# Will this change to a Trainium2 kernel pass its check?

The kernel runs 3 model parts in a row (ast, sdxl, stablelm) on the 8 cores of one Trainium2 chip. It is written with Tile and Bass and kept as a source tree under src/, which a build step joins into one file. The check builds it, runs it in the instruction-level simulator with the race detector on, and compares the outputs with a reference. The source before the change passes.

## The change

~~~diff
--- a/src/ast/layer.py
+++ b/src/ast/layer.py
@@ -4,7 +4,7 @@
 from src.common.attend import attend
 from src.common.consts import clear_qk, zero_row
 from src.common.dims import CORES, OWN
-def run(k, p, fillers, constants, sdxl, after_share):
+def run(k, p, warm, constants, sdxl):
     nc = k.nc
     clear_qk(k, p.Q, p.K, p.V)
     loaded = k.loaded("x", nc.vector)
@@ -14,13 +14,13 @@
     p.cols.turn(k.arena.banks[0])
     for i in range(LAYERS):
         x = p.x_in if i == 0 else p.x
-        qkv(k, p, i, x, pieces, fillers.pop(0))
+        qkv(k, p, i, x, pieces, warm)
         p.ones = zero_row(k, p.Q)
         attend(k, p, HEADS, window=31, filler=constants if i == 1 else None)
         if i == 1:
             sdxl.load_wide(k, ("b_o",))
         pieces = out(k, p, i)
-        pieces = mlp(k, p, i, pieces, i == LAYERS - 1, fillers.pop(0), *after_share if i == 1 else ())
+        pieces = mlp(k, p, i, pieces, i == LAYERS - 1, warm)
     return pieces
 def gather(k, p, y0_all):
     k.dve.wait(k.nc.gpsimd, p.x_mark)
--- a/src/ast/mlp.py
+++ b/src/ast/mlp.py
@@ -1,7 +1,7 @@
 from src.ast.config import CHUNKS, EPS, OWN_BLOCKS, PIECES
 from src.common.dims import ALU, OWN
 from src.common.mlp import Mlp, Norm, biased, hidden, share
-def mlp(k, p, i, pieces, last, filler, after_share=lambda: None):
+def mlp(k, p, i, pieces, last, filler):
     cols = p.cols
     norm = Norm(CHUNKS, EPS, lambda c: cols.get(("g_m", i), c), lambda c: cols.get(("b_m", i), c), on_act=2, groups=(((0, 1), "pair"),))
     c = Mlp(
@@ -16,7 +16,6 @@
         window=27,
     )
     share(k, p, norm, p.x, pieces, filler)
-    after_share()
     xb_mark = biased(k, p, c)
     hidden(k, p, c)
     sibling(k, p, i)
--- a/src/common/arena.py
+++ b/src/common/arena.py
@@ -47,7 +47,7 @@
     Vc=(35840, 3840),
     sdxl_hT=(57600, 3840),
     mem=(62208, 4096),
-    memT=(51968, 4096),
+    memT=(49920, 4096),
     q2=(21760, 3840),
     PTc=(39680, 3840),
     mix_tok=(27904, 2560),
--- a/src/schedule.py
+++ b/src/schedule.py
@@ -32,12 +32,6 @@
         identity(k)
         k.norm.start(k)
         memory.constants(k, s)
-        def keys_values():
-            memory.keys(k, s)
-            memory.values(k, s)
-        def turn_memory():
-            memory.turn(k, s)
-            k.warm(7, k.arena.banks[5])
         def warm():
             k.warm(14, k.arena.banks[5])
         def constants():
@@ -49,7 +43,7 @@
             q.cols.load(nc.sync)
             q.load_angles(k)
         a.more_loads = more_loads
-        pieces = ast.run(k, a, [warm, warm, turn_memory, keys_values], constants, s, [lambda: memory.send(k, s)])
+        pieces = ast.run(k, a, warm, constants, s)
     with section(k, "sdxl_attention", apart=(y0_all,), late=lambda: hand_over(k, y0_all, "y0", ranks=(0,))):
         pieces = sdxl.attention(k, s, a.y0, pieces, a.x_mark, lambda: ast.gather(k, a, y0_all))
     store(tc, outs[0], y0_all)
@@ -68,13 +62,9 @@
         store(tc, outs[2][first : first + n, :], rows)
     print("loads outside the windows:", k.stream.late)
 def stream_order(k, a, s, q):
-    items, early = a.items(k), s.early_items(k)
-    def before(name, new):
-        at = [e.name for e in items].index(name)
-        items[at:at] = new
-    before("ast1_k", early[:1])
-    before("ast1_up0", early[1:])
-    return items + sdxl_plan.weights(k) + lm_plan.weights(k)
+    weights = sdxl_plan.weights(k)
+    at = [e.name for e in weights].index("sdxl_o0")
+    return a.items(k) + weights[:at] + s.memory_items(k) + weights[at:] + lm_plan.weights(k)
 def store(tc, out, src):
     for arm in tc.SwitchCoreId([mybir.EngineType.SP]):
         if rank_of(arm) == 0:
--- a/src/sdxl/cross_attention.py
+++ b/src/sdxl/cross_attention.py
@@ -2,6 +2,7 @@
 from src.common.norm import layer_norm
 from src.common.proj import block_T
 from src.common.residual import project
+from src.sdxl import memory
 from src.sdxl.config import CHUNKS, EPS, MEM, PIECES
 GROUPS = ((0, 4), (4, 4), (8, 2))
 V_COLS = HEAD + 1
@@ -9,8 +10,10 @@
     nc, cols = k.nc, p.cols
     sources = [(p.x[:, a:z], tally, mark) for a, z, tally, mark in pieces]
     g, b = (lambda c: cols.get("g_c", c)), (lambda c: cols.get("b_c", c))
-    warm = lambda: k.warm(14, k.arena.banks[5])
-    for tally, mark in layer_norm(k, p.x, sources, EPS, CHUNKS, g, b, k.arena.banks[6:8], on_act=3, filler=warm):
+    filler = lambda: memory.keys_values(k, p)
+    ready = layer_norm(k, p.x, sources, EPS, CHUNKS, g, b, k.arena.banks[6:8], on_act=3, filler=filler)
+    memory.send(k, p)
+    for tally, mark in ready:
         tally.wait(nc.tensor, mark)
     for half, bank in enumerate(k.arena.banks[0:2]):
         w = k.stream.use(f"sdxl_cq{half}")
--- a/src/sdxl/layer.py
+++ b/src/sdxl/layer.py
@@ -11,7 +11,7 @@
     qkv(k, p, y0, pieces)
     p.ones = zero_row(k, p.Q)
     gather()
-    attend(k, p, HEADS, window=52)
+    attend(k, p, HEADS, window=66)
     p.load_wide(k, ("b_co", "b_down"))
     memory.clear_q2(k, p)
     return out(k, p, y0)
--- a/src/sdxl/memory.py
+++ b/src/sdxl/memory.py
@@ -15,9 +15,8 @@
         k.pool.wait(nc.gpsimd, k.pool.at)
         k.pool.tick(nc.gpsimd.memset(p.q2[rows, :, side, :], 0.0))
 def turn(k, p):
-    nc, banks, sums = k.nc, k.arena.banks, k.exchange.sent("sums")
+    nc, banks = k.nc, k.arena.banks
     k.loaded("mem", nc.tensor)
-    sums.wait(nc.scalar, sums.at)
     for h in range(2):
         bank = banks[4 + h]
         bank.claim(nc.tensor)
@@ -30,6 +29,10 @@
         k.act.tick(nc.scalar.copy(dst, out.rearrange("p (c m) -> p c m", c=8)))
         bank.give(k.act)
     p.memT_mark = k.act.at
+def keys_values(k, p):
+    turn(k, p)
+    keys(k, p)
+    values(k, p)
 def keys(k, p):
     nc, bank = k.nc, k.arena.banks[4]
     w = k.stream.use("sdxl_ck")
--- a/src/sdxl/plan.py
+++ b/src/sdxl/plan.py
@@ -58,7 +58,7 @@
     def columns(self, k):
         parts = [(key, k.ins[f"sdxl_{key}"][:]) for key in COLUMN_KEYS]
         return Columns(k, "sdxl", KEPT + KEPT_PLAN["cols"][0] + 480, parts, SHARED + SHARED_PLAN["scratch"][0] + 256)
-    def early_items(self, k):
+    def memory_items(self, k):
         return [
             Side("mem", lambda: k.side("mem", self.mem[:], k.ins["sdxl_mem"][:, :]), 4096),
             *memory_weights(k),
--- a/src/sdxl/self_attention.py
+++ b/src/sdxl/self_attention.py
@@ -17,7 +17,7 @@
     )
     pieces = pieces + [(0, WIDTH - WRAP, *pieces[-1][2:])]
     share(k, p, norm, y0, pieces, lambda: k.warm(14, k.arena.banks[5]), buffer=p.h_pair, blocks=WRAP // 128)
-    k.stream.window(13, p.got["pair_a"])
+    k.stream.window(26, p.got["pair_a"])
     k.warm(9, k.arena.banks[5])
     for tally, mark in [*p.h_ready, p.got["pair_a"]]:
         tally.wait(k.nc.tensor, mark)
~~~

## Review

The diff moves memT in src/common/arena.py from offset 51968 to 49920 and delays the memory work into cross attention. Which tiles in the arena's table share bytes 49920 to 54016 with memT, and which share the bytes of mem?

~~~text
$ cat -n src/common/arena.py | sed -n '1,80p'
1	from src.common.dims import BANK, BF16, F32, P
2	from src.common.tally import Slot
3	RING = 91 * 1024
4	KEPT = RING
5	KEPT_PLAN = dict(
6	    ident=(0, 256),
7	    cols=(256, 1024),
8	    wide=(1280, 9216),
9	    x=(10496, 5120),
10	    xb=(15616, 5120),
11	    xn=(20736, 2560),
12	    hT=(23296, 1920),
13	    mix_in=(25216, 1920),
14	    stats=(27136, 192),
15	    small=(27328, 64),
16	    nm2=(27392, 64),
17	    nmb=(27456, 64),
18	    recs=(27520, 64),
19	    onehot=(27584, 1024),
20	    nmc=(28608, 64),
21	    nmcT=(28672, 1152),
22	    kvc=(29824, 832),
23	    lm_tables=(30656, 512),
24	    lm_cos=(31168, 672),
25	    lm_sin=(31840, 672),
26	    lm_masks=(32512, 512),
27	    idle=(33024, 1024),
28	    lm_shift=(34048, 32),
29	    lm_bias=(34080, 32),
30	)
31	KEPT_BYTES = 34112
32	SHARED = KEPT + KEPT_BYTES
33	SHARED_PLAN = dict(
34	    qT=(0, 1920),
35	    kT=(1920, 1920),
36	    v=(3840, 2560),
37	    Q=(6400, 3840),
38	    K=(10240, 4608),
39	    V=(14848, 3840),
40	    PT0=(18688, 4608),
41	    PT1=(23296, 4608),
42	    mixT=(27904, 2304),
43	    mixn0=(30208, 384),
44	    mixn1=(30592, 384),
45	    scratch=(30976, 2304),
46	    KTc=(33280, 2560),
47	    Vc=(35840, 3840),
48	    sdxl_hT=(57600, 3840),
49	    mem=(62208, 4096),
50	    memT=(51968, 4096),
51	    q2=(21760, 3840),
52	    PTc=(39680, 3840),
53	    mix_tok=(27904, 2560),
54	    hT_all=(49920, 7680),
55	    sdxl_part=(21760, 7680),
56	    ast_hT=(39680, 2304),
57	    ast_hid=(41984, 4608),
58	    ast_part=(46592, 1536),
59	    ast_sums=(48128, 1536),
60	    sums_in=(39680, 10240),
61	    hid=(57600, 7680),
62	    act0=(65280, 768),
63	    act1=(66048, 768),
64	    lm_hT=(0, 7680),
65	    lm_xres=(12288, 1536),
66	    lm_mix_all=(13824, 10240),
67	    lm_q=(24064, 1344),
68	    lm_k=(25408, 1344),
69	    lm_t0=(26752, 1344),
70	    lm_t1=(28096, 1344),
71	    lm_spun0=(29440, 1344),
72	    lm_spun1=(30784, 1344),
73	    lm_Q=(32128, 2688),
74	    lm_K=(34816, 2688),
75	    lm_PT0=(37504, 1920),
76	    lm_PT1=(39424, 1920),
77	    lm_V=(41344, 1600),
78	    lm_mix=(42944, 1536),
79	    lm_mixT=(44480, 1280),
80	    lm_vT=(45760, 1344),
~~~

The table still has memT at 51968; the diff puts it at 49920 to 54016, inside hT_all (49920, 7680), with sums_in ending at 49920; mem (62208, 4096) shares bytes with hid, act0 and act1. Hunk src/sdxl/memory.py drops the wait on sums: what do turn, keys, values and send write, wait for and use as banks?

~~~text
$ cat -n src/sdxl/memory.py | sed -n '1,80p'
1	from src.common.dims import BF16, HEAD, P
2	from src.sdxl.config import CHUNKS, MEM, MEM_CHUNKS, OWN_KV
3	def constants(k, p):
4	    nc = k.nc
5	    def pool(emit):
6	        k.pool.wait(nc.gpsimd, k.pool.at)
7	        k.pool.tick(emit())
8	    pool(lambda: nc.gpsimd.memset(p.Vc[:, :, HEAD], 1.0))
9	    pool(lambda: nc.gpsimd.memset(p.nmcT[:], 0.0))
10	    pool(lambda: nc.gpsimd.tensor_copy(p.onehot[:], k.ident[:, 0:4].unsqueeze(2).to_broadcast([P, 4, P])))
11	def clear_q2(k, p):
12	    nc = k.nc
13	    k.pe.wait(nc.gpsimd, k.pe.at)
14	    for side, rows in ((0, slice(HEAD, P)), (1, slice(0, HEAD))):
15	        k.pool.wait(nc.gpsimd, k.pool.at)
16	        k.pool.tick(nc.gpsimd.memset(p.q2[rows, :, side, :], 0.0))
17	def turn(k, p):
18	    nc, banks, sums = k.nc, k.arena.banks, k.exchange.sent("sums")
19	    k.loaded("mem", nc.tensor)
20	    sums.wait(nc.scalar, sums.at)
21	    for h in range(2):
22	        bank = banks[4 + h]
23	        bank.claim(nc.tensor)
24	        out = bank.ap.bitcast(BF16)
25	        for j in range(8):
26	            c = 8 * h + j
27	            ins = nc.tensor.transpose(out[:, j * P : (j + 1) * P], p.mem[:, c * P : (c + 1) * P], k.ident[:])
28	        k.pe.wait(nc.scalar, k.pe.tick(ins))
29	        dst = p.memT[:, 8 * h : 8 * h + 8, :]
30	        k.act.tick(nc.scalar.copy(dst, out.rearrange("p (c m) -> p c m", c=8)))
31	        bank.give(k.act)
32	    p.memT_mark = k.act.at
33	def keys(k, p):
34	    nc, bank = k.nc, k.arena.banks[4]
35	    w = k.stream.use("sdxl_ck")
36	    k.act.wait(nc.tensor, p.memT_mark)
37	    bank.claim(nc.tensor)
38	    for rows, col in ((P, 0), (OWN_KV - P, P)):
39	        for c in range(MEM_CHUNKS):
40	            ins = nc.tensor.matmul(
41	                bank.ap[:rows, col : col + MEM], lhsT=w[:, c, col : col + rows], rhs=p.memT[:, c, :], start=c == 0, stop=c == MEM_CHUNKS - 1
42	            )
43	    m = k.pe.tick(ins)
44	    k.stream.release("sdxl_ck", m)
45	    k.pe.wait(nc.scalar, m)
46	    k.act.tick(nc.scalar.copy(p.k_own[:, 0, :], bank.ap[:, :MEM]))
47	    k.act.tick(nc.scalar.copy(p.k_own[: OWN_KV - P, 1, :], bank.ap[: OWN_KV - P, MEM : 2 * MEM]))
48	    bank.give(k.act)
49	def values(k, p):
50	    nc, bank = k.nc, k.arena.banks[5]
51	    w = k.stream.use("sdxl_cv")
52	    bank.claim(nc.tensor)
53	    for c in range(MEM_CHUNKS):
54	        ins = nc.tensor.matmul(bank.ap[:, :OWN_KV], lhsT=p.memT[:, c, :], rhs=w[:, c, :], start=c == 0, stop=c == MEM_CHUNKS - 1)
55	    m = k.pe.tick(ins)
56	    k.stream.release("sdxl_cv", m)
57	    k.pe.wait(nc.scalar, m)
58	    k.act.tick(nc.scalar.copy(p.v_own[:], bank.ap[:, :OWN_KV]))
59	    bank.give(k.act)
60	    p.v_own_mark = k.act.at
61	def send(k, p):
62	    k.act.wait(k.nc.gpsimd, p.v_own_mark)
63	    k.exchange.send("memory", lambda me, to: key_moves(p, me) + value_moves(p, me))
64	    p.got["memory"] = k.exchange.got("memory", 8)
65	def cuts(start, count, *steps):
66	    edges = {0, count}
67	    for origin, step in steps:
68	        edges |= {e for e in range(1, count) if (start + e - origin) % step == 0}
69	    edges = sorted(edges)
70	    return [(a, b - a) for a, b in zip(edges, edges[1:])]
71	def key_moves(p, me):
72	    out, first = [], OWN_KV * me
73	    for s, n in cuts(first, OWN_KV, (0, P), (first, P)):
74	        g = first + s
75	        out.append((p.k_own[s % P : s % P + n, s // P, :], p.KTc[g % P : g % P + n, g // P, :]))
76	    return out
77	def value_moves(p, me):
78	    out, first = [], OWN_KV * me
79	    for s, n in cuts(first, OWN_KV, (0, HEAD)):
80	        head, e = divmod(first + s, HEAD)
~~~

The arena table puts KTc at 33280 and Vc at 35840, with PTc nearby. The hunk in src/sdxl/cross_attention.py puts keys_values in the filler and send after layer_norm: which tiles, banks, ring pieces and received parts does the rest of this file use, and in what order?

~~~text
$ cat -n src/sdxl/cross_attention.py | sed -n '1,80p'
1	from src.common.dims import ACTF, ALU, AXIS, BF16, HEAD, OWN, P, SCALE
2	from src.common.norm import layer_norm
3	from src.common.proj import block_T
4	from src.common.residual import project
5	from src.sdxl.config import CHUNKS, EPS, MEM, PIECES
6	GROUPS = ((0, 4), (4, 4), (8, 2))
7	V_COLS = HEAD + 1
8	def queries(k, p, pieces):
9	    nc, cols = k.nc, p.cols
10	    sources = [(p.x[:, a:z], tally, mark) for a, z, tally, mark in pieces]
11	    g, b = (lambda c: cols.get("g_c", c)), (lambda c: cols.get("b_c", c))
12	    warm = lambda: k.warm(14, k.arena.banks[5])
13	    for tally, mark in layer_norm(k, p.x, sources, EPS, CHUNKS, g, b, k.arena.banks[6:8], on_act=3, filler=warm):
14	        tally.wait(nc.tensor, mark)
15	    for half, bank in enumerate(k.arena.banks[0:2]):
16	        w = k.stream.use(f"sdxl_cq{half}")
17	        bank.claim(nc.tensor)
18	        for j in range(5):
19	            ins = block_T(k, bank.ap[:, j * OWN : (j + 1) * OWN], w, j * P, k.norm.hT, CHUNKS)
20	        m = k.pe.tick(ins)
21	        k.stream.release(f"sdxl_cq{half}", m)
22	        k.pe.wait(nc.vector, m)
23	        src = bank.ap[:, : 5 * OWN].rearrange("p (j n) -> p j n", j=5)
24	        for side, rows in enumerate((slice(0, HEAD), slice(HEAD, P))):
25	            k.dve.tick(nc.vector.tensor_copy(p.q2[rows, 5 * half : 5 * half + 5, side, :], src[rows]))
26	        bank.give(k.dve)
27	    k.norm.hT_free = [(k.pe, k.pe.at)]
28	    k.dve.wait(nc.tensor, k.dve.at)
29	def scores(k, p, n):
30	    nc = k.nc
31	    bank = k.arena.banks[n % 2]
32	    bank.claim(nc.tensor)
33	    for j in range(4):
34	        pair, side = 2 * n + j // 2, j % 2
35	        ins = nc.tensor.matmul(bank.ap[:OWN, j * MEM : (j + 1) * MEM], lhsT=p.q2[:, pair, side, :], rhs=p.KTc[:, pair, :], start=True, stop=True)
36	    k.pe.wait(nc.vector, k.pe.tick(ins))
37	    src = bank.ap[:OWN].rearrange("t (j m) -> t j m", j=4)
38	    k.dve.tick(nc.vector.tensor_reduce(p.nmc[:, 4 * n : 4 * n + 4], src, axis=AXIS.X, op=ALU.max, negate=True))
39	    bank.give(k.dve)
40	    return k.dve.at
41	def maxima(k, p, g, mark):
42	    nc, bank = k.nc, k.arena.banks[7]
43	    first, count = GROUPS[g]
44	    k.dve.wait(nc.tensor, mark)
45	    bank.claim(nc.tensor)
46	    out = bank.ap.bitcast(BF16)[:count, : 2 * OWN]
47	    for side in range(2):
48	        src = p.nmc[:, 2 * first + side : 2 * (first + count) : 2]
49	        ins = nc.tensor.transpose(out[:, side * OWN : (side + 1) * OWN], src, k.ident[:OWN, :OWN])
50	    k.pe.wait(nc.scalar, k.pe.tick(ins))
51	    k.act.tick(nc.scalar.copy(p.nmcT[:count, g, :], out))
52	    bank.give(k.act)
53	    return k.act.at
54	def probs(k, p, g, mark):
55	    nc = k.nc
56	    first, count = GROUPS[g]
57	    k.act.wait(nc.tensor, mark)
58	    marks = []
59	    for half in range(count // 2):
60	        bank = k.arena.banks[2 + half]
61	        bank.claim(nc.tensor)
62	        for j in range(2):
63	            pair = first + 2 * half + j
64	            out = bank.ap[:, j * 2 * OWN : (j + 1) * 2 * OWN]
65	            nc.tensor.matmul(out, lhsT=p.KTc[:, pair, :], rhs=p.q2[:, pair].rearrange("p s n -> p (s n)"), start=True, stop=False)
66	            ins = nc.tensor.matmul(out, lhsT=p.onehot[:, pair - first, :], rhs=p.nmcT[:, g, :], start=False, stop=True)
67	        k.pe.wait(nc.scalar, k.pe.tick(ins))
68	        dst = p.PTc[:, 2 * first + 4 * half : 2 * first + 4 * half + 4, :].rearrange("p h n -> p (h n)")
69	        marks.append(k.act.tick(nc.scalar.activation(dst, bank.ap[:, : 4 * OWN], ACTF.Exp, scale=SCALE)))
70	        bank.give(k.act)
71	    return marks
72	def values(k, p, g, marks):
73	    nc = k.nc
74	    first, count = GROUPS[g]
75	    for half in range(count // 2):
76	        bank = k.arena.banks[4 + half]
77	        k.act.wait(nc.tensor, marks[half])
78	        bank.claim(nc.tensor)
79	        heads = slice(2 * first + 4 * half, 2 * first + 4 * half + 4)
80	        for j in range(4):
~~~

Cross attention reads KTc in scores and probs; turn claims banks 4 and 5, queries banks 0 and 1 and layer_norm banks 6 and 7. Still open: memT against hT_all, mem against hid, and when KTc and Vc are received. In lines 80 onward, where are the waits on got memory and who calls queries?

~~~text
$ cat -n src/sdxl/cross_attention.py | sed -n '80,130p'
80	        for j in range(4):
81	            h = heads.start + j
82	            ins = nc.tensor.matmul(bank.ap[:OWN, j * V_COLS : (j + 1) * V_COLS], lhsT=p.PTc[:, h, :], rhs=p.Vc[:, h, :V_COLS], start=True, stop=True)
83	        k.pe.wait(nc.vector, k.pe.tick(ins))
84	        src = bank.ap[:OWN, : 4 * V_COLS].rearrange("t (j e) -> t j e", j=4)
85	        rec = p.rec[:, heads]
86	        k.dve.wait(nc.vector, k.dve.tick(nc.vector.reciprocal(rec, src[:, :, HEAD])))
87	        wide = rec.unsqueeze(2).to_broadcast([OWN, 4, HEAD])
88	        k.dve.tick(nc.vector.tensor_tensor(p.mix_tok[:, heads, :], src[:, :, :HEAD], wide, op=ALU.mult))
89	        bank.give(k.dve)
90	    return k.dve.at
91	def turn(k, p, g, mark):
92	    nc, bank = k.nc, k.arena.banks[6]
93	    first, count = GROUPS[g]
94	    k.dve.wait(nc.tensor, mark)
95	    bank.claim(nc.tensor)
96	    out = bank.ap.bitcast(BF16)
97	    for j in range(count):
98	        src = p.mix_tok[:, 2 * (first + j) : 2 * (first + j) + 2, :].rearrange("t h e -> t (h e)")
99	        ins = nc.tensor.transpose(out[:, j * OWN : (j + 1) * OWN], src, k.ident[:OWN, :OWN])
100	    k.pe.wait(nc.scalar, k.pe.tick(ins))
101	    src = out[:, : count * OWN].rearrange("e (j t) -> e j t", j=count)
102	    k.act.tick(nc.scalar.copy(p.mix_in[:, first : first + count, :], src))
103	    bank.give(k.act)
104	def cross(k, p, pieces):
105	    nc = k.nc
106	    k.pool.wait(nc.tensor, k.pool.at)
107	    queries(k, p, pieces)
108	    tally, mark = p.got["memory"]
109	    tally.wait(nc.tensor, mark)
110	    k.exchange.sent("mix").wait(nc.vector, k.exchange.sent("mix").at)
111	    k.pe.wait(nc.scalar, k.pe.at)
112	    def warm(n):
113	        k.warm(n, k.arena.banks[5])
114	    marks = [scores(k, p, 0), scores(k, p, 1)]
115	    warm(3)
116	    marks += [scores(k, p, 2), scores(k, p, 3)]
117	    rows = [maxima(k, p, 0, marks[1])]
118	    marks.append(scores(k, p, 4))
119	    warm(2)
120	    done = [probs(k, p, 0, rows[0])]
121	    rows.append(maxima(k, p, 1, marks[3]))
122	    rows.append(maxima(k, p, 2, marks[4]))
123	    warm(2)
124	    done.append(probs(k, p, 1, rows[1]))
125	    m = values(k, p, 0, done[0])
126	    done.append(probs(k, p, 2, rows[2]))
127	    warm(2)
128	    turn(k, p, 0, m)
129	    m = values(k, p, 1, done[1])
130	    turn(k, p, 1, m)
~~~

From the table and memory.py: the hazards named are memT over hT_all, mem over hid, act0 and act1, k_own and v_own over unknown neighbours, and the exchange count of memory. Which lines of src/ place or use these tiles, and where do got, sent and send stand for each exchange?

~~~text
$ grep -rnE 'hT_all|sums_in|sdxl_part|k_own|v_own|memT|p\.mem\b|self\.mem\b|"mem"|h_pair|exchange\.(send|sent|got)' src
src/sdxl/self_attention.py:19:    share(k, p, norm, y0, pieces, lambda: k.warm(14, k.arena.banks[5]), buffer=p.h_pair, blocks=WRAP // 128)
src/sdxl/layer.py:22:    k.exchange.send("y1", lambda me, to: [(p.y1[:, :], y1_all[me * OWN : (me + 1) * OWN, :])] if to == 0 else [])
src/sdxl/layer.py:23:    k.exchange.got("y1", CORES)
src/sdxl/mlp.py:61:    moves = [(p.part[q : q + n, chunk, :], p.sums_in[row : row + n, slot, :]) for row, n, chunk, q in runs]
src/sdxl/mlp.py:62:    k.exchange.send("sums", lambda me, to: moves, distances=(slot,), ends=lambda d: f"sums{d}")
src/sdxl/mlp.py:77:            rhs = p.sums_in[:, slot, part] if slot else p.part[:OWN, 0, part]
src/sdxl/plan.py:32:        self.h_pair, self.h_pair_read = a.shared("sdxl_hT", [P, 2, CHUNKS, OWN], BF16), None
src/sdxl/plan.py:38:        self.mem = a.shared("mem", [MEM, MEM_CHUNKS * P], BF16)
src/sdxl/plan.py:39:        self.memT = a.shared("memT", [P, MEM_CHUNKS, MEM], BF16)
src/sdxl/plan.py:40:        self.k_own = a.kept("kvc", [P, 2, MEM], BF16, tag="k_own")
src/sdxl/plan.py:41:        self.v_own = a.put("v_own", [MEM, OWN_KV], BF16, KEPT + KEPT_PLAN["kvc"][0] + 512)
src/sdxl/plan.py:51:        self.hT_all = a.shared("hT_all", [P, 4, CHUNKS, OWN], BF16)
src/sdxl/plan.py:54:        self.part = a.shared("sdxl_part", [P, 3, WIDTH], BF16)
src/sdxl/plan.py:55:        self.sums_in = a.shared("sums_in", [OWN, 4, WIDTH], BF16)
src/sdxl/plan.py:63:            Side("mem", lambda: k.side("mem", self.mem[:], k.ins["sdxl_mem"][:, :]), 4096),
src/sdxl/memory.py:18:    nc, banks, sums = k.nc, k.arena.banks, k.exchange.sent("sums")
src/sdxl/memory.py:19:    k.loaded("mem", nc.tensor)
src/sdxl/memory.py:27:            ins = nc.tensor.transpose(out[:, j * P : (j + 1) * P], p.mem[:, c * P : (c + 1) * P], k.ident[:])
src/sdxl/memory.py:29:        dst = p.memT[:, 8 * h : 8 * h + 8, :]
src/sdxl/memory.py:32:    p.memT_mark = k.act.at
src/sdxl/memory.py:36:    k.act.wait(nc.tensor, p.memT_mark)
src/sdxl/memory.py:41:                bank.ap[:rows, col : col + MEM], lhsT=w[:, c, col : col + rows], rhs=p.memT[:, c, :], start=c == 0, stop=c == MEM_CHUNKS - 1
src/sdxl/memory.py:46:    k.act.tick(nc.scalar.copy(p.k_own[:, 0, :], bank.ap[:, :MEM]))
src/sdxl/memory.py:47:    k.act.tick(nc.scalar.copy(p.k_own[: OWN_KV - P, 1, :], bank.ap[: OWN_KV - P, MEM : 2 * MEM]))
src/sdxl/memory.py:54:        ins = nc.tensor.matmul(bank.ap[:, :OWN_KV], lhsT=p.memT[:, c, :], rhs=w[:, c, :], start=c == 0, stop=c == MEM_CHUNKS - 1)
src/sdxl/memory.py:58:    k.act.tick(nc.scalar.copy(p.v_own[:], bank.ap[:, :OWN_KV]))
src/sdxl/memory.py:60:    p.v_own_mark = k.act.at
src/sdxl/memory.py:62:    k.act.wait(k.nc.gpsimd, p.v_own_mark)
src/sdxl/memory.py:63:    k.exchange.send("memory", lambda me, to: key_moves(p, me) + value_moves(p, me))
src/sdxl/memory.py:64:    p.got["memory"] = k.exchange.got("memory", 8)
src/sdxl/memory.py:75:        out.append((p.k_own[s % P : s % P + n, s // P, :], p.KTc[g % P : g % P + n, g // P, :]))
src/sdxl/memory.py:81:        out.append((p.v_own[:, s : s + n], p.Vc[:, head, e : e + n]))
src/sdxl/cross_attention.py:110:    k.exchange.sent("mix").wait(nc.vector, k.exchange.sent("mix").at)
src/common/arena.py:50:    memT=(51968, 4096),
src/common/arena.py:54:    hT_all=(49920, 7680),
src/common/arena.py:55:    sdxl_part=(21760, 7680),
src/common/arena.py:60:    sums_in=(39680, 10240),
src/common/mlp.py:15:    buffer = p.hT_all if buffer is None else buffer
src/common/mlp.py:19:        if p.h_pair_read:
src/common/mlp.py:20:            p.h_pair_read[0].wait(eng, p.h_pair_read[1])
(61 lines in all)
~~~

Cross waits got memory on the tensor engine before scores; line 64 of src/sdxl/memory.py passes 8 to got, and Side mem lands through k.side. The diff places memory_items before sdxl_o0 although queries runs later. Where do Side, window, use, release, late, side and loaded have their code?

~~~text
$ grep -rnE 'class |def (side|loaded|use|release|window|issue|send|sent|got|warm|start|layer_norm|share|stream|advance|check|fits)\b|stream\.(use|window|release|late)|k\.side|Side\(|load_wide\(|h_pair_read' src
src/sdxl/self_attention.py:20:    k.stream.window(13, p.got["pair_a"])
src/sdxl/self_attention.py:33:    k.stream.window(80, (tally, mark))
src/sdxl/layer.py:15:    p.load_wide(k, ("b_co", "b_down"))
src/sdxl/mlp.py:32:    k.stream.window(33, (k.pe, k.pe.at))
src/sdxl/mlp.py:43:                w = k.stream.use(f"sdxl_down{m // 5}")
src/sdxl/mlp.py:58:        k.stream.release(f"sdxl_down{i}")
src/sdxl/plan.py:23:class Plan:
src/sdxl/plan.py:32:        self.h_pair, self.h_pair_read = a.shared("sdxl_hT", [P, 2, CHUNKS, OWN], BF16), None
src/sdxl/plan.py:63:            Side("mem", lambda: k.side("mem", self.mem[:], k.ins["sdxl_mem"][:, :]), 4096),
src/sdxl/plan.py:66:    def load_wide(self, k, keys):
src/sdxl/plan.py:69:            k.side(f"sdxl_{key}", self.wide_of(key), k.ins[f"sdxl_{key}"][:].partition_broadcast(OWN))
src/sdxl/memory.py:35:    w = k.stream.use("sdxl_ck")
src/sdxl/memory.py:44:    k.stream.release("sdxl_ck", m)
src/sdxl/memory.py:51:    w = k.stream.use("sdxl_cv")
src/sdxl/memory.py:56:    k.stream.release("sdxl_cv", m)
src/sdxl/memory.py:61:def send(k, p):
src/sdxl/cross_attention.py:16:        w = k.stream.use(f"sdxl_cq{half}")
src/sdxl/cross_attention.py:21:        k.stream.release(f"sdxl_cq{half}", m)
src/sdxl/cross_attention.py:112:    def warm(n):
src/schedule.py:27:        k.stream.window(2)
src/schedule.py:29:        k.stream.window(10)
src/schedule.py:41:        def warm():
src/schedule.py:47:            k.stream.window(8, h_arrived)
src/schedule.py:69:    print("loads outside the windows:", k.stream.late)
src/common/norm.py:2:class NormBuffers:
src/common/norm.py:11:    def start(self, k):
src/common/norm.py:30:def layer_norm(k, x, pieces, eps, blocks, gain, shift, banks, on_act, targets=None, out=None, cols=None, again=0, filler=None):
src/common/arena.py:86:class Arena:
src/common/core.py:7:class Core:
src/common/core.py:23:    def warm(self, n, bank, cols=512):
src/common/core.py:31:    def side(self, name, out, in_, queue=None):
src/common/core.py:43:    def loaded(self, name, *engines):
src/common/stream.py:7:class Entry:
src/common/stream.py:14:class HalfEntry(Entry):
src/common/stream.py:19:class Side:
src/common/stream.py:22:class Stream:
src/common/stream.py:34:    def use(self, name, eng=None):
src/common/stream.py:42:    def release(self, name, mark=None):
src/common/stream.py:44:    def window(self, kilobytes, *after):
src/common/mlp.py:3:class Norm:
(92 lines in all)
~~~

The list places Stream, Side, window, use and release in src/common/stream.py, and k.side and loaded in src/common/core.py. Does the ring need releases in the order of use, and what guards the DMA of Side mem against earlier readers of its bytes?

~~~text
$ cat -n src/common/stream.py | sed -n '1,80p'
1	from src.common.arena import RING
2	from src.common.chip import ARMS, rank_of
3	from src.common.dims import HEAD, P
4	from src.common.tally import Tally
5	STEP = 3200
6	AHEAD = 4
7	class Entry:
8	    def __init__(self, name, src, chunks, cols):
9	        self.name, self.src, self.chunks, self.cols = name, src, chunks, cols
10	        self.bytes = 2 * chunks * cols
11	        self.offset = self.ap = None
12	        self.marks = []
13	        self.freed = None
14	class HalfEntry(Entry):
15	    def __init__(self, name, w, chunks, heads):
16	        self.w, self.widths = w, [n * HEAD for _, n in heads.runs[0]]
17	        self.firsts = [[first * HEAD for first, _ in half] for half in heads.runs]
18	        super().__init__(name, None, chunks, sum(self.widths))
19	class Side:
20	    def __init__(self, name, emit, size):
21	        self.name, self.emit, self.bytes = name, emit, size
22	class Stream:
23	    def __init__(self, k):
24	        self.k, self.nc, self.eng = k, k.nc, k.nc.sync
25	        self.sems = [Tally(k.tc, f"load{i}") for i in range(2 * AHEAD)]
26	        self.queue, self.resident, self.by_name, self.late = [], [], {}, []
27	        self.head = 0
28	        self.steps = []
29	    def add(self, items):
30	        self.queue += items
31	        for e in items:
32	            assert e.name not in self.by_name, e.name
33	            self.by_name[e.name] = e
34	    def use(self, name, eng=None):
35	        e = self.by_name[name]
36	        while e.ap is None:
37	            self.late.append(self.queue[0].name)
38	            assert self._next(), f"{name}: the ring is too small for this order"
39	        for tally, mark in e.marks:
40	            tally.wait(eng or self.nc.tensor, mark)
41	        return e.ap
42	    def release(self, name, mark=None):
43	        self.by_name[name].freed = self.k.pe.at if mark is None else mark
44	    def window(self, kilobytes, *after):
45	        left = 1024 * kilobytes
46	        while self.queue and self.queue[0].bytes <= left:
47	            size = self.queue[0].bytes
48	            for tally, mark in after:
49	                tally.wait(self.eng, mark)
50	            if not self._next():
51	                return
52	            left -= size
53	    def _next(self):
54	        e = self.queue[0]
55	        if isinstance(e, Side):
56	            self.queue.pop(0)
57	            e.emit()
58	            return True
59	        at = self.head if self.head + e.bytes <= RING else 0
60	        over = [r for r in self.resident if r.offset < at + e.bytes and r.offset + r.bytes > at]
61	        if any(r.freed is None for r in over):
62	            return False
63	        self.queue.pop(0)
64	        for r in over:
65	            self.k.pe.wait(self.eng, r.freed)
66	        self.resident = [r for r in self.resident if r not in over] + [e]
67	        e.offset = at
68	        flat = self.k.arena.ring[:, at // 2 : at // 2 + e.bytes // 2]
69	        e.ap = flat.rearrange("p (c m) -> p c m", c=e.chunks)
70	        step = max(1, STEP // (2 * e.cols))
71	        for c in range(0, e.chunks, step):
72	            part = slice(c, min(c + step, e.chunks))
73	            if isinstance(e, HalfEntry):
74	                self._step(lambda rank: self._half(e, part, rank % 2), by_rank=True, loads=2)
75	            else:
76	                self._step(lambda rank: [(e.ap[:, part], e.src[:, part])])
77	        e.marks = self.steps[-AHEAD:]
78	        self.head = at + e.bytes
79	        return True
80	    def _half(self, e, part, half):
~~~

The list places share near src/common/mlp.py line 15, where buffer defaults to p.hT_all and h_pair_read is waited on. Which send and mark does share use, and is there a wait that relied on after_share or the memory send?

~~~text
$ cat -n src/common/mlp.py | sed -n '1,70p'
1	from src.common.dims import ACTF, ALU, OWN, P
2	from src.common.norm import layer_norm
3	class Norm:
4	    def __init__(self, chunks, eps, gain, shift, on_act, groups, lands_on=(), **layer_norm):
5	        self.chunks, self.eps, self.gain, self.shift, self.on_act = chunks, eps, gain, shift, on_act
6	        self.groups, self.lands_on, self.layer_norm = groups, lands_on, layer_norm
7	class Mlp:
8	    def __init__(self, layer, chunks, blocks, gated, bias, wide, norm, entry, window):
9	        self.layer, self.chunks, self.blocks, self.gated = layer, chunks, blocks, gated
10	        self.bias, self.wide, self.groups, self.norm, self.entry, self.window = bias, wide, norm.groups, norm, entry, window
11	        self.width = chunks * P
12	def share(k, p, c, x, pieces, filler=None, buffer=None, blocks=None):
13	    nc, ex = k.nc, k.exchange
14	    sources = [(x[:, a:z], tally, mark) for a, z, tally, mark in pieces]
15	    buffer = p.hT_all if buffer is None else buffer
16	    out, sent = buffer[:, 0], ex.sent(c.groups[-1][1])
17	    for eng in (nc.vector, nc.scalar):
18	        sent.wait(eng, sent.at)
19	        if p.h_pair_read:
20	            p.h_pair_read[0].wait(eng, p.h_pair_read[1])
21	    p.h_ready = layer_norm(k, x, sources, c.eps, blocks or c.chunks, c.gain, c.shift, k.arena.banks[6:8], c.on_act, out=out, filler=filler, **c.layer_norm)
22	    for tally, mark in p.h_ready:
23	        tally.wait(nc.gpsimd, mark)
24	    if c.lands_on:
25	        ex.drain(*c.lands_on)
26	    src = out.rearrange("p c n -> p (c n)")
27	    names = {s: name for slots, name in c.groups for s in slots if s}
28	    to_slot = lambda me, to: [(src, buffer[:, me ^ to].rearrange("p c n -> p (c n)"))]
29	    ex.send(c.groups[-1][1], to_slot, distances=list(names), ends=lambda d: names[d])
30	    for slots, name in c.groups:
31	        p.got[name] = ex.got(name, sum(1 for s in slots if s))
32	def biased(k, p, c):
33	    k.loaded(c.wide[0], k.nc.vector)
34	    return k.dve.tick(k.nc.vector.tensor_tensor(p.xb[:, : c.width], p.x[:, : c.width], c.wide[1], op=ALU.add))
35	def hidden(k, p, c):
36	    nc, banks = k.nc, k.arena.banks
37	    unit = 0
38	    k.warm(8, banks[5])
39	    names = ("gate", "up") if c.gated else ("up",)
40	    for tally, mark in p.h_ready:
41	        tally.wait(nc.tensor, mark)
42	    for slots, got in c.groups:
43	        tally, mark = p.got[got]
44	        tally.wait(nc.tensor, mark)
45	        if slots is c.groups[-1][0]:
46	            k.stream.window(c.window, (tally, mark))
47	        n = len(slots)
48	        cols = slice(slots[0] * OWN, (slots[-1] + 1) * OWN)
49	        for m in range(c.blocks):
50	            out = p.hid[:, m, cols]
51	            for i, name in enumerate(names):
52	                bank = banks[(len(names) * unit + i) % 6]
53	                entry, block, last = c.entry(name, m)
54	                w = k.stream.use(entry)
55	                bank.claim(nc.tensor)
56	                for j in range(c.chunks):
57	                    ins = nc.tensor.matmul(
58	                        bank.ap[:, : n * OWN].rearrange("p (r n) -> p r n", r=n),
59	                        lhsT=w[:, j, block * P : (block + 1) * P],
60	                        rhs=p.hT_all[:, slots[0] : slots[-1] + 1, j, :],
61	                        start=j == 0,
62	                        stop=j == c.chunks - 1,
63	                    )
64	                mark = k.pe.tick(ins)
65	                if last and slots is c.groups[-1][0]:
66	                    k.stream.release(entry, mark)
67	                bias, src = c.bias(name, m), bank.ap[:, : n * OWN]
68	                if i == 0:
69	                    act = p.acts[unit % 2] if c.gated else None
70	                    k.pe.wait(nc.scalar, mark)
~~~

Share writes buffer[:, 0], so hT_all slot 0 begins where memT now lies; release is by mark and _next refuses an unfreed overlap. The lost wait in turn named sums: which lines of src/ast send sums, write their source, place tiles or wait on sent, and on which engine?

~~~text
$ grep -rnE 'sent\(|\.send\(|ex\.|exchange|p\.part|a\.shared\(|a\.put\(|hT_all|p\.sums|stream\.|load_wide|filler' src/ast
src/ast/layer.py:7:def run(k, p, fillers, constants, sdxl, after_share):
src/ast/layer.py:17:        qkv(k, p, i, x, pieces, fillers.pop(0))
src/ast/layer.py:19:        attend(k, p, HEADS, window=31, filler=constants if i == 1 else None)
src/ast/layer.py:21:            sdxl.load_wide(k, ("b_o",))
src/ast/layer.py:23:        pieces = mlp(k, p, i, pieces, i == LAYERS - 1, fillers.pop(0), *after_share if i == 1 else ())
src/ast/layer.py:27:    k.exchange.send("y0", lambda me, to: [(p.y0[:, :], y0_all[me * OWN : (me + 1) * OWN, :])] if to == 0 else [])
src/ast/layer.py:28:    k.exchange.got("y0", CORES)
src/ast/mlp.py:4:def mlp(k, p, i, pieces, last, filler, after_share=lambda: None):
src/ast/mlp.py:18:    share(k, p, norm, p.x, pieces, filler)
src/ast/mlp.py:26:        w = k.stream.use(f"ast{i}_down{m // CHUNKS}")
src/ast/mlp.py:31:    nc, ex = k.nc, k.exchange
src/ast/mlp.py:32:    ex.sent("sum").wait(nc.vector, ex.sent("sum").at)
src/ast/mlp.py:36:        k.dve.tick(nc.vector.tensor_copy(p.part[:, at : at + cols], bank.ap[:OWN, :cols]))
src/ast/mlp.py:39:    ex.send("sum", lambda me, to: [(p.part[:], p.sums_in[:])], distances=(1,))
src/ast/mlp.py:40:    p.got["sum"] = ex.got("sum", 1)
src/ast/mlp.py:49:        k.stream.release(f"ast{i}_down{j}", m)
src/ast/mlp.py:54:        ins = nc.tensor.matmul(bank.ap[:OWN, :cols], lhsT=k.ident[:OWN, :OWN], rhs=p.sums_in[:, part], start=False, stop=True)
src/ast/plan.py:31:        self.x_in = a.put("x_in", [OWN, WIDTH], BF16, SHARED + SHARED_PLAN["PT1"][0])
src/ast/plan.py:34:        self.y0 = a.put("ast_y0", [OWN, WIDTH], BF16, KEPT + KEPT_PLAN["x"][0] + 3072)
src/ast/plan.py:36:        self.qT, self.kT, self.v = (a.shared(n, s, BF16, tag=f"ast_{n}") for n, s in (("qT", [P, 3, 2 * OWN]), ("kT", [P, 3, 2 * OWN]), ("v", [OWN, 2, WIDTH // 2])))
src/ast/plan.py:37:        self.Q = a.shared("Q", [P, 5 * UNIT], BF16)
src/ast/plan.py:38:        self.K = a.shared("K", [P, 3, TOKENS], BF16)
src/ast/plan.py:39:        self.V = a.shared("V", [P, 6, 3 * (HEAD + 2)], BF16)
src/ast/plan.py:40:        self.mixT = a.shared("mixT", [P, TOKENS], BF16, tag="ast_mixT")
src/ast/plan.py:43:        self.mixn = [Slot(a.shared(f"mixn{i}", [P, 3, HEAD], BF16)[:]) for i in range(2)]
src/ast/plan.py:44:        self.PT = [Slot(a.shared(f"PT{i}", [P, 6, UNIT], BF16)[:]) for i in range(2)]
src/ast/plan.py:45:        self.hT_all = self.h_pair = a.shared("ast_hT", [P, 2, CHUNKS, OWN], BF16)
src/ast/plan.py:47:        self.hid = a.shared("ast_hid", [P, OWN_BLOCKS, 2 * OWN], BF16)
src/ast/plan.py:49:        self.part = a.shared("ast_part", [OWN, WIDTH], BF16)
src/ast/plan.py:50:        self.sums_in = a.shared("ast_sums", [OWN, WIDTH], BF16)
src/ast/plan.py:55:    def load_wide(self, k, i, keys=WIDE_KEYS):
src/ast/plan.py:68:        wide = [Side(f"ast_wide{i}{key}", lambda i=i, key=key: self.load_wide(k, i, (key,)), 1536) for i in range(LAYERS) for key in WIDE_KEYS]
src/ast/attention.py:6:def qkv(k, p, i, x, pieces, filler):
src/ast/attention.py:9:    share(k, p, norm, x, pieces, filler)
src/ast/attention.py:34:    k.stream.window(13, (tally, mark))
~~~

The filler of layer_norm now runs turn, keys and values; the list puts layer_norm at src/common/norm.py line 30. Where does it call the filler, and which banks, ticks and marks stand on either side of it?

~~~text
$ cat -n src/common/norm.py | sed -n '1,80p'
1	from src.common.dims import ACTF, ALU, BF16, F32, OWN, P
2	class NormBuffers:
3	    def __init__(self, k):
4	        a = k.arena
5	        self.stats = a.kept("stats", [OWN, 8, 6], F32)
6	        self.small = a.kept("small", [OWN, 8], F32)
7	        self.xn = a.kept("xn", [OWN, 1280], BF16)
8	        self.hT = a.kept("hT", [P, 10, OWN], BF16)
9	        self.xn_free = []
10	        self.hT_free = []
11	    def start(self, k):
12	        k.pool.tick(k.nc.gpsimd.memset(self.small[:, 7:8], -0.5))
13	def statistics(k, pieces, eps, again=0):
14	    nc, b = k.nc, k.norm
15	    V = nc.vector
16	    for i, (src, tally, mark) in enumerate(pieces):
17	        tally.wait(V, mark)
18	        k.dve.tick(V.bn_stats(b.stats[:, i, :], src))
19	    k.dve.wait(V, k.dve.at)
20	    n = len(pieces)
21	    if again:
22	        k.dve.wait(V, k.dve.tick(V.tensor_copy(b.stats[:, n : n + again, :], b.stats[:, :again, :])))
23	    mean, var, rs = b.small[:, 0:1], b.small[:, 1:2], b.small[:, 2:3]
24	    m = k.dve.tick(V.bn_aggr(b.small[:, 0:2], b.stats[:, : n + again, :].rearrange("p a b -> p (a b)")))
25	    k.dve.wait(V, m)
26	    k.dve.wait(nc.gpsimd, k.dve.tick(V.tensor_scalar(rs, var, eps, None, ALU.add)))
27	    k.pool.wait(nc.gpsimd, k.pool.at)
28	    k.pool.wait(V, k.pool.tick(nc.gpsimd.tensor_tensor(rs, rs, b.small[:, 7:8], op=ALU.pow)))
29	    return mean, rs
30	def layer_norm(k, x, pieces, eps, blocks, gain, shift, banks, on_act, targets=None, out=None, cols=None, again=0, filler=None):
31	    nc, b = k.nc, k.norm
32	    out = b.hT if out is None else out
33	    cols = cols or slice(0, OWN)
34	    targets = targets or (lambda block: [block])
35	    mean, rs = statistics(k, pieces, eps, again)
36	    for tally, mark in b.xn_free:
37	        tally.wait(nc.vector, mark)
38	    half = (blocks + 1) // 2
39	    marks = []
40	    for a, z in ((0, half), (half, blocks)):
41	        part = slice(a * P, z * P)
42	        marks.append(k.dve.tick(nc.vector.tensor_scalar(b.xn[:, part], x[:, part], mean, rs, ALU.subtract, ALU.mult)))
43	    if filler:
44	        filler()
45	    split = blocks - on_act
46	    groups = [(0, split, banks[0], nc.vector, k.dve), (split, blocks, banks[1], nc.scalar, k.act)]
47	    turned = []
48	    for a, z, bank, _, _ in groups:
49	        bank.claim(nc.tensor)
50	        for c in range(a, z):
51	            k.dve.wait(nc.tensor, marks[0 if c < half else 1])
52	            dst = bank.ap.bitcast(BF16)[:, (c - a) * OWN : (c - a + 1) * OWN]
53	            t = nc.tensor.transpose(dst, b.xn[:, c * P : (c + 1) * P], k.ident[:OWN, :OWN])
54	        turned.append(k.pe.tick(t))
55	    b.xn_free = [(k.pe, k.pe.at)]
56	    for (a, z, bank, eng, tally), mark in zip(groups, turned):
57	        k.pe.wait(eng, mark)
58	        for t2, m2 in b.hT_free:
59	            t2.wait(eng, m2)
60	        if gain is None:
61	            src = bank.ap.bitcast(BF16)[:, : (z - a) * OWN].rearrange("p (c n) -> p c n", n=OWN)[:, :, cols]
62	            dst = out[:, a:z, :]
63	            tally.tick(nc.vector.tensor_copy(dst, src) if eng is nc.vector else nc.scalar.copy(dst, src))
64	            bank.give(tally)
65	            continue
66	        for c in range(a, z):
67	            src = bank.ap.bitcast(BF16)[:, (c - a) * OWN : (c - a + 1) * OWN][:, cols]
68	            for to in targets(c):
69	                if eng is nc.vector:
70	                    k.dve.tick(nc.vector.tensor_scalar(out[:, to, :], src, gain(to), shift(to), ALU.mult, ALU.add))
71	                else:
72	                    k.act.tick(nc.scalar.activation(out[:, to, :], src, ACTF.Identity, bias=shift(to), scale=gain(to)))
73	        bank.give(tally)
74	    return [(k.dve, k.dve.at), (k.act, k.act.at)]
~~~

The filler runs before banks 6 and 7 are claimed, with the DVE marks of line 42 already taken; the PE marks waited on at line 57 are taken after it, at line 54. AST sends sum, not sums. The list points to src/common/core.py: how do side and loaded order the mem load, and on which queue and semaphore?

~~~text
$ cat -n src/common/core.py | sed -n '1,60p'
1	from src.common.arena import Arena
2	from src.common.chip import ARMS, rank_of
3	from src.common.dims import BF16, P
4	from src.common.exchange import Exchange
5	from src.common.stream import Stream
6	from src.common.tally import Tally
7	class Core:
8	    def __init__(self, tc, ins, outs):
9	        self.tc, self.nc, self.ins, self.outs = tc, tc.nc, ins, outs
10	        self.pe = Tally(tc, "pe_done")
11	        self.act = Tally(tc, "act_done")
12	        self.dve = Tally(tc, "dve_done")
13	        self.pool = Tally(tc, "pool_done")
14	        self.loads = {}
15	        self.arena = Arena(tc.nc)
16	        self.ident = self.arena.kept("ident", [P, P], BF16)
17	        self.idle = self.arena.kept("idle", [P, 512], BF16)
18	        self.stream = Stream(self)
19	        self.exchange = Exchange(self)
20	    def start_warm(self):
21	        self.dve.tick(self.nc.vector.memset(self.idle[:], 0.0))
22	        self.idle_mark = self.dve.at
23	    def warm(self, n, bank, cols=512):
24	        nc = self.nc
25	        if not n:
26	            return
27	        self.dve.wait(nc.tensor, self.idle_mark)
28	        bank.claim(nc.tensor)
29	        for _ in range(n):
30	            nc.tensor.matmul(bank.ap[:, :cols], lhsT=self.idle[:, :P], rhs=self.idle[:, :cols], start=True, stop=True)
31	    def side(self, name, out, in_, queue=None):
32	        if name not in self.loads:
33	            self.loads[name] = Tally(self.tc, f"load_{name}")
34	        self.loads[name].tick((queue or self.nc.sync).dma_start(out=out, in_=in_), 16)
35	    def side_by_half(self, name, outs, halves, queue=None):
36	        queue = queue or self.nc.sync
37	        if name not in self.loads:
38	            self.loads[name] = Tally(self.tc, f"load_{name}")
39	        for arm in queue.switch_core_id(n=ARMS):
40	            for out, in_ in zip(outs, halves[rank_of(arm) % 2]):
41	                queue.dma_start(out=out, in_=in_).then_inc(self.loads[name].sem, 16)
42	        self.loads[name].expect(16 * len(outs))
43	    def loaded(self, name, *engines):
44	        tally = self.loads[name]
45	        for eng in engines:
46	            tally.wait(eng, tally.at)
47	        return tally, tally.at
~~~

The send in memory.py now follows the self attention exchanges, on gpsimd after v_own_mark. Which class keeps the counts of send, sent, got and drain, does memory have its own semaphore, and where else is drain or lands_on tied to memory?

~~~text
$ grep -rnE 'lands_on|drain|Tally\(|class Exchange|ends|"memory"|got\[|def (send|sent|got)|\.remote|self\.(queue|order|sems|names|tallies)|clear\(' src
src/sdxl/self_attention.py:20:    k.stream.window(13, p.got["pair_a"])
src/sdxl/self_attention.py:22:    for tally, mark in [*p.h_ready, p.got["pair_a"]]:
src/sdxl/self_attention.py:32:    tally, mark = p.got["mix"]
src/sdxl/mlp.py:15:        lands_on=("q", "k", "v", "mix", "memory"),
src/sdxl/mlp.py:59:def send_slot(k, p, slot):
src/sdxl/mlp.py:62:    k.exchange.send("sums", lambda me, to: moves, distances=(slot,), ends=lambda d: f"sums{d}")
src/sdxl/mlp.py:71:            tally, mark = got[slot]
src/sdxl/memory.py:61:def send(k, p):
src/sdxl/memory.py:63:    k.exchange.send("memory", lambda me, to: key_moves(p, me) + value_moves(p, me))
src/sdxl/memory.py:64:    p.got["memory"] = k.exchange.got("memory", 8)
src/sdxl/cross_attention.py:108:    tally, mark = p.got["memory"]
src/schedule.py:57:        pieces = sdxl.rest(k, s, pieces, lambda: lm.clear(k, q))
src/schedule.py:66:        k.exchange.drain()
src/common/section.py:7:    fin = Tally(k.tc, f"done_{name}")
src/common/section.py:21:    fin = Tally(k.tc, f"handed_{name}")
src/common/core.py:10:        self.pe = Tally(tc, "pe_done")
src/common/core.py:11:        self.act = Tally(tc, "act_done")
src/common/core.py:12:        self.dve = Tally(tc, "dve_done")
src/common/core.py:13:        self.pool = Tally(tc, "pool_done")
src/common/core.py:33:            self.loads[name] = Tally(self.tc, f"load_{name}")
src/common/core.py:38:            self.loads[name] = Tally(self.tc, f"load_{name}")
src/common/stream.py:25:        self.sems = [Tally(k.tc, f"load{i}") for i in range(2 * AHEAD)]
src/common/stream.py:26:        self.queue, self.resident, self.by_name, self.late = [], [], {}, []
src/common/stream.py:30:        self.queue += items
src/common/stream.py:37:            self.late.append(self.queue[0].name)
src/common/stream.py:46:        while self.queue and self.queue[0].bytes <= left:
src/common/stream.py:47:            size = self.queue[0].bytes
src/common/stream.py:54:        e = self.queue[0]
src/common/stream.py:56:            self.queue.pop(0)
src/common/stream.py:63:        self.queue.pop(0)
src/common/stream.py:91:        tally = self.sems[len(self.steps) % len(self.sems)]
src/common/mlp.py:4:    def __init__(self, chunks, eps, gain, shift, on_act, groups, lands_on=(), **layer_norm):
src/common/mlp.py:6:        self.groups, self.lands_on, self.layer_norm = groups, lands_on, layer_norm
src/common/mlp.py:24:    if c.lands_on:
src/common/mlp.py:25:        ex.drain(*c.lands_on)
src/common/mlp.py:29:    ex.send(c.groups[-1][1], to_slot, distances=list(names), ends=lambda d: names[d])
src/common/mlp.py:31:        p.got[name] = ex.got(name, sum(1 for s in slots if s))
src/common/mlp.py:43:        tally, mark = p.got[got]
src/common/exchange.py:6:class Exchange:
src/common/exchange.py:12:            self.arrivals[name] = Tally(self.k.tc, f"arrived_{name}")
(80 lines in all)
~~~

core.py gave mem its own tally, which loaded waits on in full, and arrivals are named per exchange. The drain's body, plan.weights, sizes of the out and query weights, and arena lines past 80 were not shown and stay open. Does the changed kernel pass the check?

## Verdict

1. The change delays turn, keys, values and send into cross attention, moves memT to 49920 and queues mem, ck and cv before sdxl_o0.
2. memT now reaches hT_all slot 0, which share writes locally (src/common/mlp.py:16, 21). Self-attention passes h_pair at 57600 instead. values reads memT before cq0 on the tensor engine; queries then makes DVE wait for that later tick, and cross makes ACT wait too (line 111). Peers send into hT_all likely only after scores, behind got memory, which follows every sender's v_own_mark. Closed.
3. mem (62208) lies above h_pair's end (57600+3840=61440); AST hid is at 41984. loaded waits on mem's own tally. Closed for these tiles.
4. The dropped sums wait named SDXL's exchange; AST sends sum, and mlp.py:32 guards its part on DVE. memT starts above ast_sums' end (48128+1536=49664). Closed.
5. The filler runs before banks 6 and 7 are claimed, and layer_norm keeps its earlier DVE marks. Closed.
6. KTc and Vc (33280 to 39680) arrive later; in arena lines 34 to 63 no other tile lies there. Tiles placed elsewhere are open.
7. Greatest risk: ring order. ck and cv stay unreleased while sdxl_o0 is used. _next refuses only unfreed overlaps, and ring space likely suffices; weight sizes were not read, so this stays open but weighs little.

Forecast: passes.

## The check

~~~text
tile_stack_ast_sdxl_stablelm.py: 38 modules, 2172 lines
Relative error of output 0 in the simulator: 3.789e-03
Relative error of output 1 in the simulator: 4.636e-03
Relative error of output 2 in the simulator: 4.814e-03
1 passed
~~~

## What the pass rests on

The changed kernel passed, with relative errors of at most 4.814e-03. In src/sdxl/cross_attention.py the wait on got memory now closely follows the send in queries. The earlier grep placed class Exchange in src/common/exchange.py at line 6: how are arrivals counted, and does send, got or drain wait on arrivals as well?

~~~text
$ cat -n src/common/exchange.py | sed -n '1,70p'
1	from concourse import bass
2	from src.common.chip import ARMS, ENGINES, FAR, NEAR, place_of, rank_of
3	from src.common.dims import CORES
4	from src.common.tally import Tally
5	PORTS = 32
6	class Exchange:
7	    def __init__(self, k):
8	        self.k, self.nc = k, k.nc
9	        self.arrivals, self.departures = {}, {}
10	    def arrived(self, name):
11	        if name not in self.arrivals:
12	            self.arrivals[name] = Tally(self.k.tc, f"arrived_{name}")
13	        return self.arrivals[name]
14	    def sent(self, name):
15	        if name not in self.departures:
16	            self.departures[name] = Tally(self.k.tc, f"sent_{name}")
17	        return self.departures[name]
18	    def send(self, name, plan, distances=range(CORES), ends=None):
19	        ends = ends or (lambda d: name)
20	        for d in distances:
21	            self.arrived(ends(d))
22	        counts, idle = set(), []
23	        for arm in self.nc.gpsimd.switch_core_id(n=ARMS):
24	            me = rank_of(arm)
25	            transfers = []
26	            for mask, group in ((NEAR, range(0, 4)), (FAR, range(4, 8))):
27	                pieces = []
28	                for d in distances:
29	                    if d not in group:
30	                        continue
31	                    moves = plan(me, me ^ d)
32	                    end = dict(write_sem=self.arrived(ends(d)).sem, **place_of(arm, me ^ d))
33	                    moves = [m for src, dst in moves for m in cut(src, dst)]
34	                    if mask == FAR:
35	                        moves = moves[len(moves) // 2 :] + moves[: len(moves) // 2]
36	                    pieces += [([src], [bass.Dst(dst, **end)]) for src, dst in moves]
37	                if pieces:
38	                    transfers.append(bass.RemoteDMATransfer(dma_engine_mask=mask, pieces=pieces))
39	            if transfers:
40	                self.nc.gpsimd.remote_dma_fused(transfers, local_sem=self.sent(name).sem)
41	                counts.add(ENGINES * len(transfers))
42	            else:
43	                idle.append(rank_of(arm))
44	        assert len(counts) == 1, (name, counts)
45	        if idle:
46	            for arm in self.nc.gpsimd.switch_core_id(n=ARMS):
47	                if rank_of(arm) in idle:
48	                    self.nc.gpsimd.sem_inc(self.sent(name).sem, max(counts))
49	        self.sent(name).expect(counts.pop())
50	    def spread(self, name, src, slot):
51	        self.send(name, lambda me, to: [(src, slot(me))], distances=(2, 4, 6, 1), ends=lambda d: f"{name}{d}")
52	        for arm in self.nc.vector.switch_core_id(n=ARMS):
53	            self.nc.vector.tensor_copy(slot(rank_of(arm)), src).then_inc(self.k.dve.sem, 1)
54	        self.k.dve.expect(1)
55	        marks = [(self.k.dve, self.k.dve.at), self.got(f"{name}1", 1)]
56	        for d in (2, 4, 6):
57	            tally, mark = self.got(f"{name}{d}", 1)
58	            marks.append((tally, mark))
59	            tally.wait(self.nc.gpsimd, mark)
60	            self.send(f"{name}_on", lambda me, to, d=d: [(slot(me ^ d), slot(me ^ d))], distances=(1,))
61	        return marks + [self.got(f"{name}_on", 3)]
62	    def got(self, name, senders):
63	        return self.arrived(name), self.arrived(name).expect(ENGINES * senders)
64	    def drain(self, *names):
65	        for name, tally in self.departures.items():
66	            if not names or name in names:
67	                tally.wait(self.nc.gpsimd, tally.at)
68	def cut(src, dst):
69	    side = dst if "SB" in str(dst.space) else src
70	    first, n = side.start_partition(), side.shape[0]
~~~

The same wait is a tally wait on the tensor engine with the mark from got. Class Tally is imported from src.common.tally in stream.py and core.py. What do its methods do, and does wait skip anything already waited for by that engine?

~~~text
$ grep -rnE . src/common/tally.py
1:class Tally:
2:    def __init__(self, tc, name):
3:        self.sem = tc.alloc_semaphore(name)
4:        self.at = 0
5:        self.seen = {}
6:    def tick(self, ins, by=1):
7:        ins.then_inc(self.sem, by)
8:        self.at += by
9:        return self.at
10:    def expect(self, by):
11:        self.at += by
12:        return self.at
13:    def wait(self, eng, mark):
14:        if mark > self.seen.get(eng.engine, 0):
15:            eng.wait_ge(self.sem, mark)
16:            self.seen[eng.engine] = mark
17:class Slot:
18:    def __init__(self, ap):
19:        self.ap = ap
20:        self.credits = []
21:    def claim(self, eng):
22:        for tally, mark in self.credits:
23:            tally.wait(eng, mark)
24:        self.credits = []
25:    def give(self, tally, mark=None):
26:        self.credits.append((tally, tally.at if mark is None else mark))
~~~

In the changed source, cross calls queries and then waits for memory before scores. Lines 104 to 116 of src/sdxl/cross_attention.py have shifted by the hunk: what stands between the send and the first read of KTc?

~~~text
$ cat -n src/sdxl/cross_attention.py | sed -n '8,45p'
8	V_COLS = HEAD + 1
9	def queries(k, p, pieces):
10	    nc, cols = k.nc, p.cols
11	    sources = [(p.x[:, a:z], tally, mark) for a, z, tally, mark in pieces]
12	    g, b = (lambda c: cols.get("g_c", c)), (lambda c: cols.get("b_c", c))
13	    filler = lambda: memory.keys_values(k, p)
14	    ready = layer_norm(k, p.x, sources, EPS, CHUNKS, g, b, k.arena.banks[6:8], on_act=3, filler=filler)
15	    memory.send(k, p)
16	    for tally, mark in ready:
17	        tally.wait(nc.tensor, mark)
18	    for half, bank in enumerate(k.arena.banks[0:2]):
19	        w = k.stream.use(f"sdxl_cq{half}")
20	        bank.claim(nc.tensor)
21	        for j in range(5):
22	            ins = block_T(k, bank.ap[:, j * OWN : (j + 1) * OWN], w, j * P, k.norm.hT, CHUNKS)
23	        m = k.pe.tick(ins)
24	        k.stream.release(f"sdxl_cq{half}", m)
25	        k.pe.wait(nc.vector, m)
26	        src = bank.ap[:, : 5 * OWN].rearrange("p (j n) -> p j n", j=5)
27	        for side, rows in enumerate((slice(0, HEAD), slice(HEAD, P))):
28	            k.dve.tick(nc.vector.tensor_copy(p.q2[rows, 5 * half : 5 * half + 5, side, :], src[rows]))
29	        bank.give(k.dve)
30	    k.norm.hT_free = [(k.pe, k.pe.at)]
31	    k.dve.wait(nc.tensor, k.dve.at)
32	def scores(k, p, n):
33	    nc = k.nc
34	    bank = k.arena.banks[n % 2]
35	    bank.claim(nc.tensor)
36	    for j in range(4):
37	        pair, side = 2 * n + j // 2, j % 2
38	        ins = nc.tensor.matmul(bank.ap[:OWN, j * MEM : (j + 1) * MEM], lhsT=p.q2[:, pair, side, :], rhs=p.KTc[:, pair, :], start=True, stop=True)
39	    k.pe.wait(nc.vector, k.pe.tick(ins))
40	    src = bank.ap[:OWN].rearrange("t (j m) -> t j m", j=4)
41	    k.dve.tick(nc.vector.tensor_reduce(p.nmc[:, 4 * n : 4 * n + 4], src, axis=AXIS.X, op=ALU.max, negate=True))
42	    bank.give(k.dve)
43	    return k.dve.at
44	def maxima(k, p, g, mark):
45	    nc, bank = k.nc, k.arena.banks[7]
~~~

The wait itself sits in cross, below. What are the lines of cross in the changed file, from its def to the first scores and the end of the file?

~~~text
$ cat -n src/sdxl/cross_attention.py | sed -n '104,150p'
104	    src = out[:, : count * OWN].rearrange("e (j t) -> e j t", j=count)
105	    k.act.tick(nc.scalar.copy(p.mix_in[:, first : first + count, :], src))
106	    bank.give(k.act)
107	def cross(k, p, pieces):
108	    nc = k.nc
109	    k.pool.wait(nc.tensor, k.pool.at)
110	    queries(k, p, pieces)
111	    tally, mark = p.got["memory"]
112	    tally.wait(nc.tensor, mark)
113	    k.exchange.sent("mix").wait(nc.vector, k.exchange.sent("mix").at)
114	    k.pe.wait(nc.scalar, k.pe.at)
115	    def warm(n):
116	        k.warm(n, k.arena.banks[5])
117	    marks = [scores(k, p, 0), scores(k, p, 1)]
118	    warm(3)
119	    marks += [scores(k, p, 2), scores(k, p, 3)]
120	    rows = [maxima(k, p, 0, marks[1])]
121	    marks.append(scores(k, p, 4))
122	    warm(2)
123	    done = [probs(k, p, 0, rows[0])]
124	    rows.append(maxima(k, p, 1, marks[3]))
125	    rows.append(maxima(k, p, 2, marks[4]))
126	    warm(2)
127	    done.append(probs(k, p, 1, rows[1]))
128	    m = values(k, p, 0, done[0])
129	    done.append(probs(k, p, 2, rows[2]))
130	    warm(2)
131	    turn(k, p, 0, m)
132	    m = values(k, p, 1, done[1])
133	    turn(k, p, 1, m)
134	    warm(2)
135	    m = values(k, p, 2, done[2])
136	    k.loaded("sdxl_b_co", nc.vector)
137	    xb_mark = k.dve.tick(nc.vector.tensor_tensor(p.xb[:], p.x[:], p.wide_of("b_co"), op=ALU.add))
138	    turn(k, p, 2, m)
139	    k.act.wait(nc.tensor, k.act.at)
140	    return project(k, p, "sdxl_co", p.mix_in, CHUNKS, PIECES, k.arena.banks[0:4], xb_mark)
~~~

Tally.wait emits a wait only for a mark not yet seen, and got counts every sender's arrivals, so line 112 is the tensor engine's wait for memory in cross. Which lines of the library describe when a missing arrival is reported as an uninitialized read and when as a RaceCondition?

~~~text
$ grep -rnE 'uninitialized|RaceCondition|race_detect|potentially conflicting' lib/concourse
(library or docs, not printed)
~~~

Without the tensor engine's wait for memory in cross, how does the changed kernel end?

Line 112 of src/sdxl/cross_attention.py makes the tensor engine wait until all 8 senders' parts of the memory exchange have landed. It guards KTc and Vc, which scores, probs and values read. The change sends memory just before the query matmuls (line 15). Without the wait, the first scores matmul likely reads KTc bytes that no send has written yet and should fail as a bad read; had they landed, the race detector should likely report the missing order.

~~~diff
--- a/src/sdxl/cross_attention.py
+++ b/src/sdxl/cross_attention.py
@@ -108,8 +108,6 @@
     nc = k.nc
     k.pool.wait(nc.tensor, k.pool.at)
     queries(k, p, pieces)
-    tally, mark = p.got["memory"]
-    tally.wait(nc.tensor, mark)
     k.exchange.sent("mix").wait(nc.vector, k.exchange.sent("mix").at)
     k.pe.wait(nc.scalar, k.pe.at)
     def warm(n):
~~~

The build should succeed, and the run should fail in the simulator: likely a bad read, where a scores matmul on the tensor engine reads uninitialized bytes of KTc that the memory exchange has not yet written.

~~~text
tile_stack_ast_sdxl_stablelm.py: 38 modules, 2170 lines
E   concourse.bass_interp.WorkerRaceCondition: Worker process crashed during simulation: 1 (exit code 1), 2 (exit code 1), 3 (exit code 1), 4 (exit code 1), 5 (exit code 1), 6 (exit code 1), 7 (exit code 1), 8 (exit code 1)
E   Worker 1 raised bass_rust.RaceCondition: Multi-core race on timed_kernel/KTc_142: prior op issued by core 0, current op issued by core 0 (detected on core 0)
E   READ(timed_kernel/KTc_142) without proper synchronization with prior op WRITE(timed_kernel/KTc_142) that updates arrived_memory to 8, but this READ only waited on arrived_memory >= 0.
E   Prior Instruction I-23123 :  PL RemoteDMAHostgenTriggerAnt out=[dt.bfloat16@timed_kernel/KTc_142_set:[[1280, 32], [1, 128]], dt.bfloat16@timed_kernel/KTc_142_set+40960:[[1280, 32], [1, 128]], dt.bfloat16@timed_kernel/KTc_142_set+81920:[[1280, 32], [1, 128]], dt.bfloat16@timed_kernel/KTc_142_set+122880:[[1280, 32], [1, 128]], dt.bfloat16@timed_kernel/KTc_142_set+128:[[1280, 32], [1, 128]], dt.bfloat16@timed_kernel/Vc_143_set:[[1320, 32], [1, 64]], dt.bfloat16@timed_kernel/Vc_143_set+42240:[[1320, 32], [1, 64]], dt.bfloat16@timed_kernel/Vc_143_set+84480:[[1320, 32], [1, 64]], dt.bfloat16@timed_kernel/Vc_143_set+126720:[[1320, 32], [1, 64]], dt.bfloat16@timed_kernel/Vc_143_set+66:[[1320, 32], [1, 64]], dt.bfloat16@timed_kernel/Vc_143_set+42306:[[1320, 32], [1, 64]], dt.bfloat16@timed_kernel/Vc_143_set+84546:[[1320, 32], [1, 64]], dt.bfloat16@timed_kernel/Vc_143_set+126786:[[1320, 32], [1, 64]], dt.bfloat16@timed_kernel/Vc_143_set+132:[[1320, 32], [1, 32]], dt.bfloat16@timed_kernel/Vc_143_set+42372:[[1320, 32], [1, 32]], dt.bfloat16@timed_kernel/Vc_143_set+84612:[[1320, 32], [1, 32]]
E   (The other workers' errors are in this exception's `raised`, and on stderr.)
1 failed
~~~

## Why

In src/sdxl/cross_attention.py, queries now calls memory.send after layer_norm, whose filler emits the k_own and v_own copies; cross then makes the tensor engine wait on arrived_memory before scores reads KTc. That wait stood before the change too. The changed kernel passed with it; without it, the run failed with a RaceCondition on KTc, where the READ had waited only on arrived_memory >= 0. The runs do not isolate the move of memT, the dropped line on sums or the new ring order.

The forecast of the try slipped in expecting a bad read of unwritten bytes: worker 1's printed error is the race detector's and names a WRITE to KTc as the prior operation.

With memory sent during the AST layers or inside queries, the kernel passed with the arrived_memory wait ahead of scores; the later send without it raced.

Read before the verdict: src/common/arena.py:1-80, src/sdxl/memory.py:1-80, src/sdxl/cross_attention.py:1-80, src/sdxl/cross_attention.py:80-130, src/common/stream.py:1-80, src/common/mlp.py:1-70, src/common/norm.py:1-80, src/common/core.py:1-60.
